# Will this change to a Trainium2 kernel pass its check?

The kernel runs 3 model parts in a row (fastc, vitl, phimoe) on the 8 cores of one Trainium2 chip. It is written with Tile and Bass and kept as a source tree under src/, which a build step joins into one file. The check builds it, runs it in the instruction-level simulator with the race detector on, and compares the outputs with a reference. The source before the change passes.

## The change

~~~diff
--- a/src/common/exchange.py
+++ b/src/common/exchange.py
@@ -1,5 +1,6 @@
 from contextlib import contextmanager
 from concourse import mybir
+from src.common.engines import whole
 from src.common.names import EVERYONE
 class Opened:
     def __init__(self, cc):
@@ -13,11 +14,12 @@
 def opened(m, outs, sends, stream=None):
     with m.tc.collective(replica_groups=EVERYONE, shared_outs=outs, sems=sends, stream=stream) as cc:
         yield Opened(cc)
-def everyone(m, moves, stream=None):
-    with opened(m, [out for out, *_ in moves], len(moves), stream) as cc:
+def aside(m, behind, *moves):
+    with opened(m, [out for out, *_ in moves], len(moves), "aside") as cc:
+        m.nc.gpsimd.keepalive_nop([m.nc.gpsimd.lower_ap(whole(t)) for t in behind])
         cc.send(*moves)
 def in_written_order(m):
-    return m.tc.manual_schedule(engines={mybir.EngineType.Pool})
+    return m.tc.manual_schedule(engines={mybir.EngineType.Pool, mybir.EngineType.SP})
 def to_all(out, src, pattern, **sizes):
     return out, src, "repeat", pattern, sizes or None
 def swap(out, src, pattern, **sizes):
--- a/src/fastc/attend.py
+++ b/src/fastc/attend.py
@@ -1,6 +1,6 @@
 from src.common.attention import Attention
 from src.common.engines import section
-from src.common.exchange import everyone, swap
+from src.common.exchange import swap
 from src.common.warm import keep_warm
 from src.fastc.config import GROUPS, HALO, OWN, ROWS, WINDOW
 from src.fastc.plan import ORDER, ROW_TILES
@@ -40,6 +40,6 @@
         done.act = [f.qT, f.rinv, m.const.half, *f.PT, *m.arena.pairs[2:]]
         done.dve = [f.part, f.top, f.rinv, f.mix_send, m.arena.pairs[0], m.arena.pairs[1], m.arena.pairs[3]]
         done.pool = [f.kT, f.rest, *f.PT]
-def to_owners(m, f):
-    everyone(m, [swap(f.mix_got[:, :, :].rearrange("p g (r c) -> p g r c", c=64), f.mix_send[:, :, :, :], "R p S g c -> S p g R c")])
+def to_owners(f):
+    return swap(f.mix_got[:, :, :].rearrange("p g (r c) -> p g r c", c=64), f.mix_send[:, :, :, :], "R p S g c -> S p g R c")
 
--- a/src/fastc/final.py
+++ b/src/fastc/final.py
@@ -1,5 +1,5 @@
 from src.common.engines import section
-from src.common.exchange import everyone, to_all
+from src.common.exchange import to_all
 from src.common.names import ALU
 from src.common.norms import normalize
 from src.fastc.config import EPS, GROUPS, HALO, OWN, ROWS
@@ -28,9 +28,9 @@
         done.act = [f.hT, m.arena.pairs[3]]
         done.dve = [f.x, f.y0, s.stats, s.mv, s.rstd, s.xn, f.hT, *f.bc.values(), v.bias, v.bv2, v.cols.cols, m.arena.pairs[1], m.arena.pairs[3]]
         done.pool = [s.rstd, s.mv, m.const.half]
-def to_next(m, f, v):
-    everyone(m, [to_all(v.c_all[:, :, :].rearrange("p k (r t) -> p k r t", t=OWN), f.hT[:, :, HALO : HALO + OWN], "R p k t -> S p k R t")])
-def to_rows(m, f, y0_all):
+def to_next(f, v):
+    return to_all(v.c_all[:, :, :].rearrange("p k (r t) -> p k r t", t=OWN), f.hT[:, :, HALO : HALO + OWN], "R p k t -> S p k R t")
+def to_rows(f, y0_all):
     rows = y0_all[:, :].rearrange("(r g p) f -> g r p f", g=2, p=80)
-    everyone(m, [to_all(rows[0], f.y0[HALO:ROWS, 0, :], "R p f -> S R p f"), to_all(rows[1], f.y0[0:80, 1, :], "R p f -> S R p f")], stream="rows")
+    return to_all(rows[0], f.y0[HALO:ROWS, 0, :], "R p f -> S R p f"), to_all(rows[1], f.y0[0:80, 1, :], "R p f -> S R p f")
 
--- a/src/fastc/qkv.py
+++ b/src/fastc/qkv.py
@@ -1,5 +1,5 @@
 from src.common.engines import Banks, section
-from src.common.exchange import in_written_order, opened, swap
+from src.common.exchange import swap
 from src.common.names import ACT, ALU
 from src.common.norms import normalize, turn
 from src.fastc.config import EPS, HALO, OWN, WINDOW
@@ -68,14 +68,10 @@
         act.did(nc.scalar.activation(out=f.rinv[:, 1:2], in_=m.const.half[0:84, 0:1], func=ACT.Exp))
         done.pe = [m.const.ones, f.rows, f.hT, f.wv, m.arena.pairs[2]]
         done.act = [f.va, f.vb, f.rinv, m.const.half, m.arena.pairs[2]]
-def to_heads(m, f):
-    with in_written_order(m):
-        with opened(m, [f.qT[0:64, :], f.kT[0:64, :]], 2) as cc:
-            queries_keys(m, f)
-            cc.send(swap(f.qT[0:64, HALO : HALO + 1280].rearrange("p (r t) -> p r t", t=OWN), f.qk[0:64, :, :], "R p S t -> S p R t"),
-                    swap(f.kT[0:64, :].rearrange("p (r t) -> p r t", t=OWN), f.qk[64:128, :, :], "R p S t -> S p R t"))
-        with opened(m, [f.V[:, :, 0:64]], 2, stream="values") as cc:
-            values(m, f)
-            cc.send(swap(f.V[:, 0:8, 0:64], f.va[:, :, :], "R p S c -> S p R c"),
-                    swap(f.V[:, 8:10, 0:64], f.vb[:, :, :], "R (j p) S c -> S (R p) j c", p=16))
+def to_heads(f):
+    return (swap(f.qT[0:64, HALO : HALO + 1280].rearrange("p (r t) -> p r t", t=OWN), f.qk[0:64, :, :], "R p S t -> S p R t"),
+            swap(f.kT[0:64, :].rearrange("p (r t) -> p r t", t=OWN), f.qk[64:128, :, :], "R p S t -> S p R t"))
+def values_to_heads(f):
+    return (swap(f.V[:, 0:8, 0:64], f.va[:, :, :], "R p S c -> S p R c"),
+            swap(f.V[:, 8:10, 0:64], f.vb[:, :, :], "R (j p) S c -> S (R p) j c", p=16))
 
--- a/src/phimoe/leave.py
+++ b/src/phimoe/leave.py
@@ -1,10 +1,9 @@
 from src.common.engines import section
-from src.common.exchange import everyone, to_all
+from src.common.exchange import to_all
 from src.common.names import ALU
 from src.phimoe.config import OWN, ROWS
 def leave(m, h):
     nc, pe, dve = m.nc, m.pe, m.dve
-    everyone(m, [to_all(h.mix_all[:, :, :], h.mix[:, :], "R p f -> S p R f")])
     with section(m, "ph_leave") as done:
         by_half = h.mix_all[:, :, :].rearrange("p (v a) (h b) -> p a v h b", a=2, b=OWN)
         for a in range(2):
@@ -19,5 +18,8 @@
         dve.did(nc.vector.tensor_tensor(h.y2[:, :], ps, xr, ALU.add))
         done.pe = [h.mixT, h.wo, m.arena.pairs[0]]
         done.dve = [h.mix_all, h.mixT, h.x_all, h.y2, m.arena.pairs[0]]
-    everyone(m, [to_all(h.y2_all[:, :].rearrange("p (r f) -> p r f", f=256), h.y2[:, :], "R p f -> S p R f")])
+def mix_to_all(h):
+    return to_all(h.mix_all[:, :, :], h.mix[:, :], "R p f -> S p R f")
+def y2_to_all(h):
+    return to_all(h.y2_all[:, :].rearrange("p (r f) -> p r f", f=256), h.y2[:, :], "R p f -> S p R f")
 
--- a/src/phimoe/qkv.py
+++ b/src/phimoe/qkv.py
@@ -1,10 +1,11 @@
-from src.common.exchange import everyone, to_all
+from src.common.exchange import to_all
 from src.common.names import ALU
 from src.common.norms import normalize
 from src.phimoe.config import EPS, OWN, ROWS
-def enter(m, v, h, y1_all):
-    everyone(m, [to_all(h.x_all[:, :, :], v.y1[96:128, :], "R p f -> S p R f")])
-    everyone(m, [to_all(y1_all[:, :].rearrange("(r p) f -> r p f", p=128), v.y1[:, :], "R p f -> S R p f")], stream="rows")
+def last_rows(v, h):
+    return to_all(h.x_all[:, :, :], v.y1[96:128, :], "R p f -> S p R f")
+def to_rows(v, y1_all):
+    return to_all(y1_all[:, :].rearrange("(r p) f -> r p f", p=128), v.y1[:, :], "R p f -> S R p f")
 def qkv(m, h):
     nc, pe, act, dve, s = m.nc, m.pe, m.act, m.dve, h.norm
     half = m.pid_dve & 1
--- a/src/schedule.py
+++ b/src/schedule.py
@@ -1,57 +1,79 @@
+from src.common.exchange import aside, in_written_order, opened
 from src.common.names import BF16
 from src.common.stream import Stream
 from src.fastc import attend as fc_attend
 from src.fastc.conv import conv
 from src.fastc.ffn import ffn
 from src.fastc.final import final, to_next, to_rows
-from src.fastc.qkv import to_heads
+from src.fastc.qkv import queries_keys, to_heads, values, values_to_heads
 from src.fastc.start import Meanwhile, load_small, start
 from src.fastc.state import Fastc
 from src.phimoe import attend as ph_attend
-from src.phimoe.leave import leave
+from src.phimoe.leave import leave, mix_to_all, y2_to_all
 from src.phimoe.prepare import prepare
-from src.phimoe.qkv import enter as ph_enter
+from src.phimoe.qkv import last_rows
+from src.phimoe.qkv import to_rows as y1_to_rows
 from src.phimoe.state import Phimoe
 from src.vitl import attend as vl_attend
 from src.vitl.enter import enter
 from src.vitl.fold import Fold
 from src.vitl.mlp import mlp, project
 from src.vitl.state import Vitl
+def fastc(m, f, v, h, stream):
+    start(m, f, stream)
+    with opened(m, [f.qT[0:64, :], f.kT[0:64, :]], 2) as cc:
+        ffn(m, f, f.xin, "f1", f.f1up, f.f1down, Meanwhile(m, f), (0, 3))
+        queries_keys(m, f)
+        cc.send(*to_heads(f))
+    with opened(m, [f.V[:, :, 0:64]], 2, "values") as cc:
+        values(m, f)
+        cc.send(*values_to_heads(f))
+    stream.start(4, 5, 6, behind=(f.kT, f.V))
+    with opened(m, [f.mix_got[:, :, :]], 1) as cc:
+        fc_attend.attend(m, f)
+        cc.send(fc_attend.to_owners(f))
+    load_small(m, f, v, h)
+    stream.start(7, 8, 9, behind=(f.mix_got,))
+    with opened(m, [v.c_all[:, :, :]], 1) as cc:
+        conv(m, f)
+        stream.start(10, 11)
+        ffn(m, f, f.x, "f2", f.f2up, f.f2down, Fold(m, v), (0, 9))
+        final(m, f, v)
+        cc.send(to_next(f, v))
+def vitl(m, f, v, h, stream, y0_all):
+    prepare(m, v, h)
+    stream.start(12, 13, behind=(v.c_all,))
+    aside(m, (v.c_all,), *to_rows(f, y0_all))
+    with opened(m, [v.mix_got[:, :, :]], 1) as cc:
+        enter(m, v)
+        stream.start(14)
+        v.load_late(m, y0_all)
+        vl_attend.attend(m, v)
+        cc.send(vl_attend.to_owners(v))
+    m.nc.sync.dma_start(out=m.outs[0][:, :], in_=y0_all[:, :])
+    project(m, v)
+    with opened(m, [h.x_all[:, :, :]], 1) as cc:
+        stream.start(15)
+        mlp(m, v, h.norm)
+        cc.send(last_rows(v, h))
+    stream.start(16, 17)
+def phimoe(m, v, h, y1_all):
+    aside(m, (h.x_all,), y1_to_rows(v, y1_all))
+    m.nc.sync.dma_start(out=m.outs[1][:, :], in_=y1_all[:, :])
+    with opened(m, [h.mix_all[:, :, :]], 1) as cc:
+        ph_attend.attend(m, h)
+        cc.send(mix_to_all(h))
+    with opened(m, [h.y2_all[:, :]], 1) as cc:
+        leave(m, h)
+        cc.send(y2_to_all(h))
+    m.nc.sync.dma_start(out=m.outs[2][:, :], in_=h.y2_all[:, :])
 def run(m):
-    nc, outs = m.nc, m.outs
-    y0_all = nc.dram_tensor("y0_all", [1280, 512], BF16)
-    y1_all = nc.dram_tensor("y1_all", [1024, 1024], BF16)
+    y0_all = m.nc.dram_tensor("y0_all", [1280, 512], BF16)
+    y1_all = m.nc.dram_tensor("y1_all", [1024, 1024], BF16)
     stream = Stream(m)
     f, v, h = Fastc(m, stream), Vitl(m, stream), Phimoe(m, stream)
-    start(m, f, stream)
-    ffn(m, f, f.xin, "f1", f.f1up, f.f1down, Meanwhile(m, f), (0, 3))
-    to_heads(m, f)
-    stream.start(4, 5, 6, behind=(f.kT, f.V))
-    fc_attend.attend(m, f)
-    fc_attend.to_owners(m, f)
-    load_small(m, f, v, h)
-    stream.start(7, 8, 9, behind=(f.mix_got,))
-    conv(m, f)
-    stream.start(10, 11)
-    ffn(m, f, f.x, "f2", f.f2up, f.f2down, Fold(m, v), (0, 9))
-    final(m, f, v)
-    to_next(m, f, v)
-    prepare(m, v, h)
-    stream.start(12, 13, behind=(v.c_all,))
-    to_rows(m, f, y0_all)
-    enter(m, v)
-    stream.start(14)
-    v.load_late(m, y0_all)
-    nc.sync.dma_start(out=outs[0][:, :], in_=y0_all[:, :])
-    vl_attend.attend(m, v)
-    vl_attend.to_owners(m, v)
-    project(m, v)
-    stream.start(15)
-    mlp(m, v, h.norm)
-    stream.start(16, 17)
-    ph_enter(m, v, h, y1_all)
-    nc.sync.dma_start(out=outs[1][:, :], in_=y1_all[:, :])
-    ph_attend.attend(m, h)
-    leave(m, h)
-    nc.sync.dma_start(out=outs[2][:, :], in_=h.y2_all[:, :])
+    with in_written_order(m):
+        fastc(m, f, v, h, stream)
+        vitl(m, f, v, h, stream, y0_all)
+        phimoe(m, v, h, y1_all)
 
--- a/src/vitl/attend.py
+++ b/src/vitl/attend.py
@@ -1,6 +1,6 @@
 from src.common.attention import Attention
 from src.common.engines import section
-from src.common.exchange import everyone, swap
+from src.common.exchange import swap
 from src.common.names import ACT
 from src.vitl.plan import ORDER
 def items(m, v):
@@ -28,6 +28,6 @@
         done.pe = [v.qT, v.kT, v.V, v.top, m.const.minus, *v.PT, *m.arena.pairs]
         done.act = [v.qT, v.rinv, m.const.half, *v.PT, *m.arena.pairs[2:]]
         done.dve = [v.top, v.rinv, v.mix_send, m.arena.pairs[0], m.arena.pairs[1], m.arena.pairs[3]]
-def to_owners(m, v):
-    everyone(m, [swap(v.mix_got[:, :, :], v.mix_send[:, :, :, :].rearrange("p s h c -> p s (h c)"), "R p S f -> S p R f")])
+def to_owners(v):
+    return swap(v.mix_got[:, :, :], v.mix_send[:, :, :, :].rearrange("p s h c -> p s (h c)"), "R p S f -> S p R f")
 
~~~

## Review

The change calls the collectives from schedule.py, most in opened blocks and two through the new function aside, and puts SP under manual order with Pool. What do opened, send, everyone and in_written_order do in exchange.py before the change?

~~~text
$ cat -n src/common/exchange.py | sed -n '1,24p'
1	from contextlib import contextmanager
2	from concourse import mybir
3	from src.common.names import EVERYONE
4	class Opened:
5	    def __init__(self, cc):
6	        self.cc, self.sems = cc, iter(cc.sems)
7	    def send(self, *moves):
8	        for out, src, kind, pattern, sizes in moves:
9	            sem = next(self.sems)
10	            inc = self.cc.remote_dma_broadcast_einops(out, src, remote_sem=sem, sizes=sizes, **{kind: pattern})
11	            self.cc.wait_inc(sem, inc, acquire=[out])
12	@contextmanager
13	def opened(m, outs, sends, stream=None):
14	    with m.tc.collective(replica_groups=EVERYONE, shared_outs=outs, sems=sends, stream=stream) as cc:
15	        yield Opened(cc)
16	def everyone(m, moves, stream=None):
17	    with opened(m, [out for out, *_ in moves], len(moves), stream) as cc:
18	        cc.send(*moves)
19	def in_written_order(m):
20	    return m.tc.manual_schedule(engines={mybir.EngineType.Pool})
21	def to_all(out, src, pattern, **sizes):
22	    return out, src, "repeat", pattern, sizes or None
23	def swap(out, src, pattern, **sizes):
24	    return out, src, "rearrange", pattern, sizes or None
~~~

Lines 16 to 18 of exchange.py open and send at once, line 20 orders Pool. Where in the libraries are collective and manual_schedule defined?

~~~text
$ grep -rnE 'def (collective|manual_schedule|tile_critical|remote_dma_broadcast_einops|wait_inc|alloc_semaphore|keepalive_nop|lower_ap)|class .*Collective|manual_schedule|shared_outs' lib/concourse
(library or docs, not printed)
~~~

The grep pointed to tile_rust.pyi line 667 for manual_schedule, and to tile.py lines 603 to 952 for the collective context. The other half is memory: at which byte offsets does vitl/state.py place c_all, mix_got, y1 and whatever shares their bytes?

~~~text
$ cat -n src/vitl/state.py | sed -n '1,56p'
1	from src.common.columns import Columns
2	from src.common.engines import section
3	from src.common.names import BF16, F32
4	from src.common.norms import NormScratch
5	from src.common.stream import RING_AT, SLOT
6	from src.vitl.config import (B_DOWN, B_O, C_ALL, COLS, HID, HT, KT, MIX_GOT, MIX_SEND, MIXT, NORM, OWN, PT, QT, SMALL,
7	                             V, X1, XB, XR, Y1)
8	class Vitl:
9	    def __init__(self, m, stream):
10	        at, i = m.arena.at, m.ins
11	        keys = ["g_a", "b_a", "g_m", "b_m", "b_up", "b_q", "b_k"]
12	        self.cols = Columns(m, "vl", [(k, i["vitl_" + k]) for k in keys], COLS)
13	        self.ba16 = at("vl_ba16", [128, 8], BF16, SMALL)
14	        self.bias = at("vl_bias", [128, 2], F32, SMALL + 32)
15	        self.bv = at("vl_bv", [1, 128], BF16, SMALL + 64)
16	        self.bv2 = at("vl_bv2", [1, 128], BF16, SMALL + 320)
17	        self.top = at("vl_top", [128, 16], BF16, COLS + 608)
18	        self.rinv = at("vl_rinv", [128, 4], F32, COLS + 640)
19	        self.c_all = at("vl_c_all", [128, 4, 1280], BF16, C_ALL)
20	        self.qT = at("vl_qT", [128, 2, 1024], BF16, QT)
21	        self.kT = at("vl_kT", [128, 2, 1024], BF16, KT)
22	        self.V = at("vl_V", [128, 8, 2, 66], BF16, V)
23	        self.PT = [at(f"vl_PT{j}", [128, 8, 256], BF16, PT + 4096 * j) for j in range(2)]
24	        self.mix_send = at("vl_mix_send", [128, 8, 2, 64], BF16, MIX_SEND)
25	        self.mix_got = at("vl_mix_got", [128, 8, 128], BF16, MIX_GOT)
26	        self.mixT = at("vl_mixT", [128, 8, 128], BF16, MIXT)
27	        self.xr = at("vl_xr", [128, 512], BF16, XR)
28	        self.b_o = at("vl_b_o", [1, 1024], BF16, B_O)
29	        self.b_down = at("vl_b_down", [128, 1024], BF16, B_DOWN)
30	        self.x = at("vl_x", [128, 1, 1024], F32, X1)
31	        self.xb = at("vl_xb", [128, 1024], F32, XB)
32	        self.norm = NormScratch(m, "vl_n", 128, 1, 1024, NORM)
33	        self.hT = at("vl_hT", [128, 8, 128], BF16, HT)
34	        self.hid = at("vl_hid", [128, 32, 128], BF16, HID)
35	        self.y1 = at("vl_y1", [128, 1024], BF16, Y1)
36	        self.raw, self.folded = (stream.place(n, 6, b, k, 384) for n, b, k in (("vl_raw", 0, 8), ("vl_folded", 6144, 4)))
37	        self.low = at("vl_low", [128, 384], F32, RING_AT + 6 * SLOT + 9216)
38	        stream.load("vl_raw", 6, self.raw, [(self.raw[:, :, 128 * j : 128 * j + 128], i["vitl_w_" + k].rearrange("(k p) n -> p k n", p=128))
39	                                            for j, k in enumerate("qkv")])
40	        self.wo = stream.add("vl_wo", 7, 0, i["vitl_w_o"])
41	        self.up = [stream.add(f"vl_up{j}", 8 + j, 0, i["vitl_w_up"][:, j * 1024 : (j + 1) * 1024]) for j in range(4)]
42	        self.down = [stream.add(f"vl_down{j}", 12 + j, 0, i["vitl_w_down"][j * 1024 : (j + 1) * 1024, :]) for j in range(4)]
43	    def load(self, m, done):
44	        self.cols.load(m, done, m.nc.sync)
45	        in_bv = m.tc.alloc_semaphore("in_vl_bv")
46	        m.nc.sync.dma_start(out=self.bv[:, :], in_=m.ins["vitl_b_v"].unsqueeze(0)).then_inc(in_bv, 16)
47	        done.more[(in_bv, 16)] = [self.bv]
48	    def load_late(self, m, y0_all):
49	        q, i, in_b, in_xr = m.nc.sync, m.ins, m.tc.alloc_semaphore("in_vl_b"), m.tc.alloc_semaphore("in_xr")
50	        with section(m, "vl_load_late") as done:
51	            self.load_late_in(q, i, in_b, in_xr, done, m, y0_all)
52	    def load_late_in(self, q, i, in_b, in_xr, done, m, y0_all):
53	        q.dma_start(out=self.b_o[:, :], in_=i["vitl_b_o"].unsqueeze(0)).then_inc(in_b, 16)
54	        q.dma_start(out=self.b_down[:, :], in_=i["vitl_b_down"].unsqueeze(0).to_broadcast([128, 1024])).then_inc(in_b, 16)
55	        q.dma_start(out=self.xr[:, :], in_=y0_all[m.ds(m.pid * OWN + 256, OWN), :]).then_inc(in_xr, 16)
56	        done.more.update({(in_b, 32): [self.b_o, self.b_down], (in_xr, 16): [self.xr, y0_all]})
~~~

At which byte offsets does phimoe/state.py place x_all, mix_all, y2_all and whatever shares their bytes?

~~~text
$ cat -n src/phimoe/state.py | sed -n '1,55p'
1	from src.common.columns import Columns
2	from src.common.names import BF16, F32
3	from src.common.norms import NormScratch
4	from src.common.stream import RING, RING_AT, SLOT
5	from src.phimoe.config import COLS, IDENT32, MASK, MIX_ALL, MIX_ORD, NORM, OWN, ROWS, SMALL, X_ALL, Y2, Y2_ALL
6	class Phimoe:
7	    def __init__(self, m, stream):
8	        at, i = m.arena.at, m.ins
9	        self.cols = Columns(m, "ph", [(k, i["phimoe_" + k]) for k in ("g_a", "b_a")], COLS, spare=2)
10	        self.ident32 = at("ident32", [128, 128], F32, IDENT32)
11	        self.mask = at("ph_mask", [64, OWN], F32, MASK)
12	        self.tiles16 = at("ph_tiles16", [OWN, 4, OWN], BF16, MASK + 64)
13	        self.rot = at("ph_rot", [128, 128], BF16, MASK + 192)
14	        fixed = RING_AT + RING * SLOT
15	        self.keys, self.values = (at("ph_" + n, [128, OWN, 2, 128], BF16, fixed + b) for n, b in (("keys", 0), ("values", 8192)))
16	        self.x_all = at("ph_x_all", [ROWS, 8, 1024], BF16, X_ALL)
17	        self.norm = NormScratch(m, "ph_n", ROWS, 1, 1024, NORM)
18	        self.next, self.m_at = SMALL, at
19	        place = self.small
20	        self.xT = place("ph_xT", [128, 8, OWN], BF16)
21	        self.scaled = place("ph_scaled", [128, 2, 8, OWN], F32)
22	        self.hT = place("ph_hT", [128, 2, 8, OWN], BF16)
23	        self.raw = place("ph_raw", [128, 5, OWN], BF16)
24	        self.qk = place("ph_qk", [128, 5, OWN], BF16)
25	        self.v_new = place("ph_v_new", [OWN, 128], BF16)
26	        self.sT = place("ph_sT", [128, 2, 64], F32)
27	        self.s_new = place("ph_s_new", [64, OWN], F32)
28	        self.P = place("ph_P", [64, 272], F32)
29	        self.Pn = place("ph_Pn", [64, 272], BF16)
30	        self.PT = place("ph_PT", [128, 2, 64], BF16)
31	        self.PT_new = place("ph_PT_new", [OWN, 64], BF16)
32	        self.stats = place("ph_stats", [64, 8], F32)
33	        self.mix = place("ph_mix", [128, 64], BF16)
34	        assert self.next <= X_ALL
35	        self.mix_all = at("ph_mix_all", [128, 8, 64], BF16, MIX_ALL)
36	        self.mixT = at("ph_mixT", [128, 16, ROWS], BF16, MIX_ORD)
37	        self.y2 = at("ph_y2", [ROWS, 256], BF16, Y2)
38	        self.y2_all = at("ph_y2_all", [ROWS, 2048], BF16, Y2_ALL)
39	        self.wq = stream.add("ph_wq", 16, 0, i["phimoe_w_q"])
40	        self.wk, self.wv, self.wo = (stream.add("ph_w" + c, 17, b, i["phimoe_w_" + c]) for c, b in (("k", 0), ("v", 4096), ("o", 8192)))
41	    def small(self, name, shape, dtype):
42	        size = 4 if dtype == F32 else 2
43	        for n in shape[1:]:
44	            size *= n
45	        self.next, at = self.next + (size + 31) // 32 * 32, self.next
46	        return self.m_at(name, shape, dtype, at)
47	    def load(self, m, done):
48	        q, i = m.nc.sync, m.ins
49	        for t, k in ((self.keys, "phimoe_k_past"), (self.values, "phimoe_v_past")):
50	            sem = m.tc.alloc_semaphore("in_" + k)
51	            for b in range(0, OWN, 8):
52	                q.dma_start(out=t[:, b : b + 8, :, :], in_=i[k][b : b + 8, 0, :, :].rearrange("b (t p) e -> p b t e", p=128)).then_inc(sem, 16)
53	            done.more[(sem, 32)] = [t]
54	        r = self.cols.n - 2
55	        self.cols.load(m, done, q, [(self.cols.rows[r + j : r + j + 1, c : c + 64], i[k]) for j, k in enumerate(("phimoe_cos", "phimoe_sin")) for c in (0, 64)])
~~~

The state files named offsets by constants. What numbers do the config constants, such as C_ALL, MIX_GOT, X_ALL and Y2_ALL, hold?

~~~text
$ grep -rnE '^[A-Z][A-Z0-9_, ]+ = |^ORDER' src
src/main.py:3:EIGHT, HEADS = ("core_a", "core_b", "hbm"), ("core_a", "core_b")
src/vitl/config.py:1:TOKENS, WIDTH, HIDDEN, HEADS = 1024, 1024, 4096, 16
src/vitl/config.py:2:FIRST = 256
src/vitl/config.py:3:OWN = 128
src/vitl/config.py:4:EPS = 1e-5
src/vitl/config.py:5:SLOPE = 1.702
src/vitl/config.py:6:COLS, SMALL = 208896, 209920
src/vitl/config.py:7:PT, Y1, V, MIX_SEND, MIX_GOT, MIXT, XR, B_O, X1, QT, KT, C_ALL = (
src/vitl/config.py:9:HID = 2048
src/vitl/config.py:10:XB, B_DOWN, NORM, HT = 31744, 35840, 37888, 40064 + 32
src/vitl/plan.py:1:ORDER = "mmm r" + "e e m e r e" + "e v m e v m e r e" * 6 + "e v e v e e" + "v v"
src/common/arena.py:2:SLAB_BYTES = 212_000
src/common/arena.py:3:BANK = 512
src/common/stream.py:3:SLOT = 16384
src/common/stream.py:4:RING = 8
src/common/stream.py:5:RING_AT = 61440
src/common/names.py:2:BF16 = mybir.dt.bfloat16
src/common/names.py:3:F32 = mybir.dt.float32
src/common/names.py:4:ACT = mybir.ActivationFunctionType
src/common/names.py:5:ALU = mybir.AluOpType
src/common/names.py:6:AXIS_X = mybir.AxisListType.X
src/common/names.py:7:EVERYONE = [list(range(8))]
src/phimoe/config.py:1:ROWS, WIDTH = 32, 2048
src/phimoe/config.py:2:OWN = 16
src/phimoe/config.py:3:EPS = 1e-6
src/phimoe/config.py:4:SCALE = 0.088388348
src/phimoe/config.py:5:COLS, IDENT32, MASK = 210496, 210944, 211456
src/phimoe/config.py:6:SMALL, X_ALL = 12288, 18432
src/phimoe/config.py:7:MIX_ALL, MIX_ORD, Y2, Y2_ALL, NORM = 34816, 35840, 36864, 43008, 47104
src/build.py:13:SRC = Path(__file__).resolve().parent
src/build.py:14:NAME = (SRC / "NAME").read_text().strip()
src/build.py:15:FUNCS = (ast.FunctionDef, ast.AsyncFunctionDef, ast.Lambda)
src/build.py:16:COMPS = (ast.ListComp, ast.SetComp, ast.DictComp, ast.GeneratorExp)
src/build.py:155:LOADED = {}
src/fastc/config.py:1:TOKENS, WIDTH, HIDDEN, HEADS = 1280, 512, 2048, 8
src/fastc/config.py:2:OWN, HALO = 160, 4
src/fastc/config.py:3:ROWS, GROUPS = 84, 2
src/fastc/config.py:4:WINDOW = ROWS * GROUPS
src/fastc/config.py:5:EPS = 1e-5
src/fastc/config.py:6:TAPS = 9
(46 lines in all)
~~~

The grep gave phimoe X_ALL 18432, MIX_ALL 34816 and Y2_ALL 43008, but the values of vitl's multi-line constants stand on vitl/config.py line 8. What values do PT, Y1, MIX_GOT, X1 and C_ALL hold there?

~~~text
$ cat -n src/vitl/config.py | sed -n '6,10p'
6	COLS, SMALL = 208896, 209920
7	PT, Y1, V, MIX_SEND, MIX_GOT, MIXT, XR, B_O, X1, QT, KT, C_ALL = (
8	    2048, 10240, 13952, 18432, 20480, 22528, 24576, 25600, 27648, 43008, 47104, 51200)
9	HID = 2048
10	XB, B_DOWN, NORM, HT = 31744, 35840, 37888, 40064 + 32
~~~

Lines 8 and 10 of vitl/config.py put vl_x at 27648 and XB at 31744, while ph_x_all runs from 18432 for 8*1024*2 = 16384 bytes to 34816. Which of those vitl tensors does mlp still touch inside the opened x_all block?

~~~text
$ cat -n src/vitl/mlp.py | sed -n '1,70p'
1	from src.common.engines import Banks, section
2	from src.common.names import ACT, ALU
3	from src.common.norms import normalize, turn
4	from src.common.warm import keep_warm
5	from src.vitl.config import EPS, SLOPE
6	def turn_mix(m, v):
7	    nc, ticks = m.nc, []
8	    for i, line in enumerate((m.act, m.dve)):
9	        ps = m.arena.bank16(6 + i)[:, 0:512]
10	        for j in range(4):
11	            t = nc.tensor.transpose(ps[:, 128 * j : 128 * j + 128], v.mix_got[:, 4 * i + j, :], m.const.ident[:, :])
12	        line.wait(m.pe.did(t))
13	        out = v.mixT[:, 4 * i : 4 * i + 4, :].rearrange("p k t -> p (k t)")
14	        ticks.append(line.did(nc.scalar.copy(out=out, in_=ps) if line is m.act else nc.vector.tensor_copy(out=out, in_=ps)))
15	    return ticks
16	def add_mix(m, v):
17	    nc, pe, dve = m.nc, m.pe, m.dve
18	    mixT, ready = turn_mix(m, v), []
19	    for c in range(2):
20	        ps, cols = m.arena.bank(4 + c), slice(512 * c, 512 * c + 512)
21	        nc.tensor.matmul(ps, lhsT=m.const.ones[0:1, 0:128], rhs=v.b_o[:, cols], start=True, stop=False)
22	        for k in range(8):
23	            pe.wait(mixT[k // 4])
24	            last = nc.tensor.matmul(ps, lhsT=v.mixT[:, k, :], rhs=v.wo[:, k, cols], start=False, stop=k == 7)
25	        dve.wait(pe.did(last))
26	        ready.append(dve.did(nc.vector.tensor_tensor(v.x[:, 0, cols], ps, v.xr[:, :], ALU.add)))
27	    return ready
28	def project(m, v):
29	    nc, pool, s = m.nc, m.pool, v.norm
30	    with section(m, "vl_project") as done:
31	        keep_warm(m, 12)
32	        ready = add_mix(m, v)
33	        xn = normalize(m, v.x, s, EPS, [ready])
34	        b = v.cols.at["b_up"]
35	        pool.did(nc.gpsimd.tensor_scalar(v.cols.cols[:, b : b + 32], v.cols.cols[:, b : b + 32], SLOPE, None, ALU.mult))
36	        pool.wait(ready[1])
37	        pool.did(nc.gpsimd.tensor_tensor(v.xb[:, :], v.x[:, 0, :], v.b_down[:, :], ALU.add))
38	        turn(m, s, v.hT, (6, 7), xn, lambda k: v.cols("g_m", k), lambda k: v.cols("b_m", k), warm=(9,))
39	        done.pe = [v.mix_got, m.const.ident, m.const.ones, v.b_o, v.mixT, v.wo, s.xn, m.arena.pairs[0], m.arena.pairs[2], m.arena.pairs[3]]
40	        done.act = [v.mixT, v.hT, v.cols.cols, m.arena.pairs[3]]
41	        done.dve = [v.mixT, v.hT, v.cols.cols, v.x, v.xr, s.stats, s.mv, s.rstd, s.xn, m.arena.pairs[2], m.arena.pairs[3]]
42	        done.pool = [s.rstd, s.mv, m.const.half, v.cols.cols, v.x, v.xb, v.b_down]
43	def mlp(m, v, next_norm):
44	    nc, pe, act, dve = m.nc, m.pe, m.act, m.dve
45	    with section(m, "vl_mlp") as done:
46	        next_norm.clear(m)
47	        banks, hid = Banks(m, (0, 1, 2, 3)), []
48	        for t in range(32):
49	            b = banks.take()
50	            ps = m.arena.bank(b)[:, 0:128]
51	            for k in range(8):
52	                last = nc.tensor.matmul(ps, lhsT=v.up[t // 8][:, k, t % 8 * 128 : t % 8 * 128 + 128], rhs=v.hT[:, k, :], start=k == 0, stop=k == 7)
53	            act.wait(pe.did(last))
54	            if t % 8 == 7 and t < 24:
55	                done.more[pe.now()] = [v.up[t // 8]]
56	            hid.append(act.did(nc.scalar.activation(out=v.hid[:, t, :], in_=ps, func=ACT.Silu, scale=SLOPE, bias=v.cols("b_up", t))))
57	            banks.give(b, hid[t])
58	        for t in range(32):
59	            pe.wait(hid[t])
60	            for c in range(2):
61	                last = nc.tensor.matmul(m.arena.bank(4 + c), lhsT=v.hid[:, t, :], rhs=v.down[t // 8][:, t % 8, 512 * c : 512 * c + 512], start=t == 0, stop=t == 31)
62	        act.did(nc.scalar.activation(out=v.rinv[:, 0:1], in_=m.const.half[:, 0:1], func=ACT.Exp))
63	        dve.wait(pe.did(last))
64	        for c in range(2):
65	            cols = slice(512 * c, 512 * c + 512)
66	            dve.did(nc.vector.scalar_tensor_tensor(v.y1[:, cols], m.arena.bank(4 + c), 1 / SLOPE, v.xb[:, cols], ALU.mult, ALU.add))
67	        done.pe = [v.up[3], *v.down, v.hT, v.hid, *m.arena.pairs[0:3]]
68	        done.act = [v.hid, v.rinv, m.const.half, v.cols.cols, m.arena.pairs[0], m.arena.pairs[1]]
69	        done.dve = [v.y1, v.xb, m.arena.pairs[2]]
70	        done.pool = [next_norm.mv]
~~~

Line 66 of mlp.py reads v.xb, bytes 31744 to 35840, inside the opened block whose x_all ends at 34816, so 3072 bytes are shared; stream.start(15) lies there too. At which tile.py lines do the collective and its ready signal stand?

~~~text
$ grep -rnE '    def collective\(|signal\(|inside the (block|collective|context)|after the ready|lazy|peers? (may|can|write)|barrier_signals' lib/concourse/tile.py
(library or docs, not printed)
~~~

The grep pointed to tile.py lines 2266 for the method and 2436 to 2527 for the signals. What do the lines that create the signal give it as outputs, and when is it traced?

~~~text
$ cat -n lib/concourse/tile.py | sed -n '2430,2509p'
(library or docs, not printed)
~~~

Tile.py lines 2481 to 2492 trace the first signal at block entry and, except for HBM pairs, release the shared APs there; the read lines had no check on overlaps used later. What do the docs say of a local access between the ready signal and the arrival?

~~~text
$ grep -rnE 'shared_outs|release=|race detector|races? (are|is)|remote (write|race)|vector clock|happens-before' docs
(library or docs, not printed)
~~~

The docs grep pointed to 02-tile.md lines 87 and 180; line 87 counts other cores' writes into a tile among the users that Tile does not see, and wants the tile named by the signal that lets them in, or in shared_outs. What do the docs say manual_schedule does to an engine's order?

~~~text
$ grep -rnE 'manual_schedule|keepalive_nop' docs/trainium-docs/programming-models
(library or docs, not printed)
~~~

Line 184 of 02-tile.md says that inside a manual_schedule region a listed engine issues in written order with Tile adding data waits, so Pool issues the x_all signal before mlp's Pool work. The c_all window is open still: does fold.py, run inside it, touch bytes 51200 to 61440?

~~~text
$ cat -n src/vitl/fold.py | sed -n '1,39p'
1	from src.common.names import ALU
2	class Fold:
3	    def __init__(self, m, v):
4	        self.m, self.v = m, v
5	    def before(self):
6	        self.cols = self.v.cols.turn(self.m, 5, line=self.m.act)
7	    def emit(self):
8	        m, v, nc, dve, pool, c = self.m, self.v, self.m.nc, self.m.dve, self.m.pool, self.v.cols
9	        t = self.cols
10	        for k in range(4):
11	            dve.wait(t)
12	            dve.wait(dve.did(nc.vector.tensor_scalar(v.low[:, :], v.raw[:, k, :], c("g_a", k), None, ALU.mult)))
13	            t = dve.did(nc.vector.scalar_tensor_tensor(v.folded[:, k, :], v.raw[:, 4 + k, :], c("g_a", 4 + k), v.low[:, :], ALU.mult, ALU.add))
14	        a = c.at["b_a"]
15	        dve.did(nc.vector.tensor_copy(out=v.ba16[:, :], in_=c.cols[:, a : a + 8]))
16	        g = nc.gpsimd
17	        pool.did(g.memset(v.qT[:, :, :], 0.0))
18	        pool.did(g.tensor_scalar(v.kT[:, :, :], m.const.ones[:, 0:1].unsqueeze(2).to_broadcast([128, 2, 1024]), m.const.ident[:, 64:65], None, ALU.mult))
19	        pool.did(g.memset(v.V[:, :, :, 64:65], 1.0))
20	    def last(self, done):
21	        v = self.v
22	        done.pe += [v.cols.rows]
23	        done.act += [v.cols.cols, self.m.arena.pairs[2]]
24	        done.dve += [v.low, v.raw, v.folded, v.cols.cols, v.ba16]
25	        done.pool += [v.qT, v.kT, v.V, self.m.const.ones, self.m.const.ident]
26	def fold_bias(m, v):
27	    nc, pe, dve, c = m.nc, m.pe, m.dve, v.cols
28	    ps = m.arena.bank(2)
29	    for j in range(2):
30	        for k in range(8):
31	            t = nc.tensor.matmul(ps[:, j : j + 1], lhsT=v.raw[:, k, 128 * j : 128 * j + 128], rhs=v.ba16[:, k : k + 1], start=k == 0, stop=k == 7)
32	    dve.wait(pe.did(t))
33	    a = c.at["b_q"]
34	    dve.did(nc.vector.tensor_tensor(v.bias[:, :], ps[:, 0:2], c.cols[:, a : a + 2], ALU.add))
35	    ps = m.arena.bank(3)[0:1, 0:128]
36	    for k in range(8):
37	        nc.tensor.matmul(ps, lhsT=v.ba16[:, k : k + 1], rhs=v.raw[:, k, 256:384], start=k == 0, stop=False)
38	    dve.wait(pe.did(nc.tensor.matmul(ps, lhsT=m.const.ones[0:1, 0:1], rhs=v.bv[:, :], start=False, stop=True)))
39	    dve.did(nc.vector.tensor_copy(out=v.bv2[:, :], in_=ps))
~~~

Fold.py lines 17 and 18 write qT and kT, 43008 to 51200, below c_all, so Fold's named tensors do not enter c_all. As for xb, mlp.py line 37 writes it, line 66 reads it, lines 42 and 69 declare it. The question for the run: does the check report this read against a remote x_all write as a data race?

## Verdict

1. The change opens the collectives, but for the two in aside, before the work that makes their sources. Tile.py lines 2481 to 2492 trace the first ready signal at entry and, except for HBM pairs, release the shared outputs with it; inside the manual_schedule region Pool issues in written order (02-tile.md line 184).
2. x_all covers 18432 to 18432+8*1024*2 = 34816, partitions 0 to 31. xb covers 31744 to 31744+1024*4 = 35840, all partitions. They share 31744 to 34816.
3. mlp.py line 37 writes xb in project, before the entry. Line 66 reads it on DVE at the end of mlp, now inside the block. Before, phimoe/qkv.py line 6 opened and sent after mlp, so the signal waited for that read.
4. Now a peer's send needs its own y1 and the entry signals, which precede the read. Slots 6 and 7 (30720 to 34816) are the ones that reach xb. Nothing read orders those remote writes behind a slower core's line 66.
5. Closed: Fold's qT and kT end at 51200, where c_all begins.
6. Open: conv.py, final.py and enter.py were not read through, nor phimoe/attend.py; a Pool or SP cycle was not worked through. These weigh less.
7. The x_all write against the xb read is likely reported as a data race.

Forecast: data race.

## The check

~~~text
tile_stack_fastc_vitl_phimoe.py: 35 modules, 1361 lines
E   concourse.bass_interp.WorkerRaceCondition: Worker process crashed during simulation: 1 (exit code 1), 2 (exit code 1), 3 (exit code 1), 4 (exit code 1), 5 (exit code 1), 6 (exit code 1), 8 (exit code 1)
E   Worker 1 raised bass_rust.RaceCondition: Multi-core race on timed_kernel/ph_x_all_209: prior op issued by core 0, current op issued by core 6 (detected on core 0)
E   WRITE(timed_kernel/ph_x_all_209) without proper synchronization with prior op READ(timed_kernel/vl_xb_181) which is core 0 DVE instruction #266, but this WRITE is only synchronized with core 0 DVE instructions through #265.
E   Prior Instruction I-3152 : DVE TensorScalarPtr wait:S[DMAHOSTGEN1_88]>=64 out=[dt.bfloat16@timed_kernel/vl_y1_188_set:[[1024, 128], [1, 512]]] in=[dt.float32@banks45_set:[[1024, 128], [1, 512]], 0.5875440658049353, dt.float32@timed_kernel/vl_xb_181_set:[[1024, 128], [1, 512]]] op0=AluOpType.mult reverse0=False op1=AluOpType.add reverse1=False apply_transpose=False is_tensor_scalar_addr=False is_scalar_tensor_tensor=True is_tensor_tensor_scan=False negate_second_output=False  update:S[did_dve]++1 layer=timed_kernel
E   Current Instruction I-3161 :  PL RemoteDMABroadcastHostgenTriggerAnt wait:S[monotonic_255]>=R[Pool_monotonic_255_cnt] out=[dt.bfloat16@timed_kernel/ph_x_all_209_set:[[8192, 32], [1, 8192]]] in=[dt.bfloat16@timed_kernel/vl_y1_188_set+98304:[[1024, 32], [1, 1024]]] contiguous_bytes=2048 remote_sem=124 remote_sem_name=collective_1_88 local_sem_update=SyncUpdate(sync_type='semaphore', id=156, ant_name='DMAHOSTGEN0_88', update_mode='sem-add-imm', update_value=16, update_reg=None) src_stride_d=0 src_stride_i=262144 src_stride_j=0 dst_stride_s=2048 dst_stride_i=262144 dst_stride_j=0 dim_i=32 dim_j=1 dst_shared=False cce=0 cce_dtype=0 replica_group_size=8 port_peer_only=False  layer=timed_kernel
E   Prior READ AP: PhysicalAccessPattern(ap=[[1024, 128], [1, 512]], offset=0, dtype=dt.float32, dynamic_ap_info=None, memref='timed_kernel/vl_xb_181', memsetref='timed_kernel/vl_xb_181_set', shape_register=None, bass_ap=None)
E   Current WRITE AP: PhysicalAccessPattern(ap=[[8192, 32], [1, 1024]], offset=6144, dtype=dt.bfloat16, dynamic_ap_info=None, memref='timed_kernel/ph_x_all_209', memsetref='timed_kernel/ph_x_all_209_set', shape_register=None, bass_ap=None)
E   Shadow view of prior READ:1790
E   Shadow view of current WRITE:1794
E   Prior Instruction Traceback:
E     File "test_sim_stack_fastc_vitl_phimoe.py", line 1161, in test_tile_stack_fastc_vitl_phimoe
E       _rtest()
E     File "test_sim_stack_fastc_vitl_phimoe.py", line 867, in test_tile_stack_fastc_vitl_phimoe
E       _ret = tile_stack_fastc_vitl_phimoe_kernel(tc, ins, outs)
E     File "src/main.py:12, in tile_stack_fastc_vitl_phimoe_kernel
E       schedule__run(common_machine__Machine(tc, ins, outs))
E     File "src/schedule.py:77, in schedule__run
E       schedule__vitl(m, f, v, h, stream, y0_all)
E     File "src/schedule.py:57, in schedule__vitl
E       vitl_mlp__mlp(m, v, h.norm)
E     File "src/vitl/mlp.py:66, in vitl_mlp__mlp
E       dve.did(nc.vector.scalar_tensor_tensor(v.y1[:, cols], m.arena.bank(4 + c), 1 / vitl_config__SLOPE, v.xb[:, cols], common_names__ALU.mult, common_names__ALU.add))
E   Current Instruction Traceback:
E     File "test_sim_stack_fastc_vitl_phimoe.py", line 1161, in test_tile_stack_fastc_vitl_phimoe
E       _rtest()
E     File "test_sim_stack_fastc_vitl_phimoe.py", line 867, in test_tile_stack_fastc_vitl_phimoe
E       _ret = tile_stack_fastc_vitl_phimoe_kernel(tc, ins, outs)
E     File "src/main.py:12, in tile_stack_fastc_vitl_phimoe_kernel
E       schedule__run(common_machine__Machine(tc, ins, outs))
E     File "src/schedule.py:77, in schedule__run
E       schedule__vitl(m, f, v, h, stream, y0_all)
E     File "src/schedule.py:58, in schedule__vitl
E       cc.send(phimoe_qkv__last_rows(v, h))
E     File "src/common/exchange.py:11, in send
E       inc = self.cc.remote_dma_broadcast_einops(out, src, remote_sem=sem, sizes=sizes, **{kind: pattern})
E     File "concourse/tile.py", line 989, in remote_dma_broadcast_einops
E     File "concourse/bass.py", line 830, in remote_dma_broadcast_einops
E   (The other workers' errors are in this exception's `raised`, and on stderr.)
1 failed
~~~

## Finding the cause

The check named mlp.py line 66's xb read on core 0 against core 6's x_all write, so the answer is a data race. Which other lines of src/ place tensors, so that a free home of 4096 bytes for xb, such as 43008 to 47104, can be tested?

~~~text
$ grep -rnE '\bat\(|m_at\(|place\(|NormScratch\(|Columns\(' src
src/vitl/state.py:12:        self.cols = Columns(m, "vl", [(k, i["vitl_" + k]) for k in keys], COLS)
src/vitl/state.py:13:        self.ba16 = at("vl_ba16", [128, 8], BF16, SMALL)
src/vitl/state.py:14:        self.bias = at("vl_bias", [128, 2], F32, SMALL + 32)
src/vitl/state.py:15:        self.bv = at("vl_bv", [1, 128], BF16, SMALL + 64)
src/vitl/state.py:16:        self.bv2 = at("vl_bv2", [1, 128], BF16, SMALL + 320)
src/vitl/state.py:17:        self.top = at("vl_top", [128, 16], BF16, COLS + 608)
src/vitl/state.py:18:        self.rinv = at("vl_rinv", [128, 4], F32, COLS + 640)
src/vitl/state.py:19:        self.c_all = at("vl_c_all", [128, 4, 1280], BF16, C_ALL)
src/vitl/state.py:20:        self.qT = at("vl_qT", [128, 2, 1024], BF16, QT)
src/vitl/state.py:21:        self.kT = at("vl_kT", [128, 2, 1024], BF16, KT)
src/vitl/state.py:22:        self.V = at("vl_V", [128, 8, 2, 66], BF16, V)
src/vitl/state.py:23:        self.PT = [at(f"vl_PT{j}", [128, 8, 256], BF16, PT + 4096 * j) for j in range(2)]
src/vitl/state.py:24:        self.mix_send = at("vl_mix_send", [128, 8, 2, 64], BF16, MIX_SEND)
src/vitl/state.py:25:        self.mix_got = at("vl_mix_got", [128, 8, 128], BF16, MIX_GOT)
src/vitl/state.py:26:        self.mixT = at("vl_mixT", [128, 8, 128], BF16, MIXT)
src/vitl/state.py:27:        self.xr = at("vl_xr", [128, 512], BF16, XR)
src/vitl/state.py:28:        self.b_o = at("vl_b_o", [1, 1024], BF16, B_O)
src/vitl/state.py:29:        self.b_down = at("vl_b_down", [128, 1024], BF16, B_DOWN)
src/vitl/state.py:30:        self.x = at("vl_x", [128, 1, 1024], F32, X1)
src/vitl/state.py:31:        self.xb = at("vl_xb", [128, 1024], F32, XB)
src/vitl/state.py:32:        self.norm = NormScratch(m, "vl_n", 128, 1, 1024, NORM)
src/vitl/state.py:33:        self.hT = at("vl_hT", [128, 8, 128], BF16, HT)
src/vitl/state.py:34:        self.hid = at("vl_hid", [128, 32, 128], BF16, HID)
src/vitl/state.py:35:        self.y1 = at("vl_y1", [128, 1024], BF16, Y1)
src/vitl/state.py:36:        self.raw, self.folded = (stream.place(n, 6, b, k, 384) for n, b, k in (("vl_raw", 0, 8), ("vl_folded", 6144, 4)))
src/vitl/state.py:37:        self.low = at("vl_low", [128, 384], F32, RING_AT + 6 * SLOT + 9216)
src/common/arena.py:10:    def at(self, name, shape, dtype, offset):
src/common/stream.py:13:        t = self.place(name, slot, inner, src.shape[0] // 128, src.shape[1])
src/common/stream.py:16:    def place(self, name, slot, inner, k, n):
src/common/stream.py:17:        return self.m.arena.at(name, [128, k, n], BF16, RING_AT + (slot % RING) * SLOT + inner)
src/common/consts.py:5:        self.ident = at("ident", [128, 128], BF16, offset)
src/common/consts.py:6:        self.minus = at("minus", [128, 128], BF16, offset + 256)
src/common/consts.py:7:        self.ones = at("ones", [128, 512], BF16, offset + 512)
src/common/consts.py:8:        self.half = at("half", [128, 8], F32, offset + 1536)
src/common/columns.py:11:        self.rows = m.arena.at(name + "_rows", [rows, 128], BF16, offset)
src/common/columns.py:12:        self.cols = m.arena.at(name + "_cols", [128, rows], F32, offset + 256)
src/common/attention.py:11:        for c in order.replace(" ", ""):
src/common/norms.py:8:        self.stats = m.arena.at(name + "_stats", [rows, groups, self.parts, 6], F32, offset)
src/common/norms.py:10:        self.mv = m.arena.at(name + "_mv", [128, groups, 2], F32, offset)
src/common/norms.py:11:        self.rstd = m.arena.at(name + "_rstd", [128, groups], F32, offset + 32)
(110 lines in all)
~~~

The first 40 of 110 lines show qT alone named at QT, 43008 to 47104, among vitl's tensors, and scratch placed by norms.py. Which bytes do vitl's scratch from 37888 and phimoe's scratch from 47104 take, and could either meet that range?

~~~text
$ cat -n src/common/norms.py | sed -n '1,63p'
1	from src.common.names import ACT, ALU, BF16, F32
2	from src.common.warm import keep_warm
3	class NormScratch:
4	    def __init__(self, m, name, rows, groups, width, offset):
5	        self.rows, self.groups, self.width = rows, groups, width
6	        self.parts = max(1, width // 512)
7	        n = groups * self.parts * 6 * 4
8	        self.stats = m.arena.at(name + "_stats", [rows, groups, self.parts, 6], F32, offset)
9	        offset += (n + 31) // 32 * 32
10	        self.mv = m.arena.at(name + "_mv", [128, groups, 2], F32, offset)
11	        self.rstd = m.arena.at(name + "_rstd", [128, groups], F32, offset + 32)
12	        self.xn = m.arena.at(name + "_xn", [rows, groups, width], BF16, offset + 64)
13	    def clear(self, m):
14	        return m.pool.did(m.nc.gpsimd.memset(self.mv[:, :, :], 1.0))
15	def normalize(m, x, s, eps, ready=(None, None)):
16	    nc, dve, pool = m.nc, m.dve, m.pool
17	    w = s.width // s.parts
18	    var = []
19	    for g in range(s.groups):
20	        for c in range(s.parts):
21	            dve.wait(ready[g][c] if isinstance(ready[g], list) else ready[g])
22	            t = dve.did(nc.vector.bn_stats(out=s.stats[:, g, c, :], in_=x[:, g, c * w : (c + 1) * w]))
23	        dve.wait(t)
24	        dve.wait(dve.did(nc.vector.bn_aggr(out=s.mv[0 : s.rows, g, :], in_=s.stats[:, g, :, :])))
25	        var.append(dve.did(nc.vector.tensor_scalar(s.mv[0 : s.rows, g, 1:2], s.mv[0 : s.rows, g, 1:2], eps, None, ALU.add)))
26	    root = []
27	    for g in range(s.groups):
28	        pool.wait(var[g])
29	        root.append(pool.did(nc.gpsimd.tensor_tensor(s.rstd[:, g : g + 1], s.mv[:, g, 1:2], m.const.half[:, 0:1], ALU.pow)))
30	    out = []
31	    for g in range(s.groups):
32	        dve.wait(root[g])
33	        out.append(dve.did(nc.vector.tensor_scalar(s.xn[:, g, :], x[:, g, :], s.mv[0 : s.rows, g, 0:1], s.rstd[0 : s.rows, g : g + 1], ALU.subtract, ALU.mult)))
34	    return out
35	def turn(m, s, out, banks, xn, gain=None, bias=None, func=ACT.Identity, warm=(0, 0)):
36	    nc, pe = m.nc, m.pe
37	    n = s.groups * s.rows
38	    per = s.width // 256
39	    assert per * n <= 1024
40	    turned = {}
41	    for g in range(s.groups):
42	        keep_warm(m, warm[g])
43	        pe.wait(xn[g])
44	        for i, b in enumerate(banks):
45	            for j in range(per):
46	                k = i * per + j
47	                to = m.arena.bank16(b)[:, j * n + g * s.rows : j * n + (g + 1) * s.rows]
48	                last = nc.tensor.transpose(to, s.xn[:, g, k * 128 : (k + 1) * 128], m.const.ident[0 : s.rows, 0 : s.rows])
49	            turned[i] = pe.did(last)
50	    ticks = []
51	    for i, b in enumerate(banks):
52	        by_act = i == 0 or func != ACT.Identity
53	        line = m.act if by_act else m.dve
54	        line.wait(turned[i])
55	        for j in range(per):
56	            k = i * per + j
57	            src = m.arena.bank16(b)[:, j * n : (j + 1) * n]
58	            if by_act:
59	                t = nc.scalar.activation(out=out[:, k, :], in_=src, func=func, scale=gain(k), bias=bias(k))
60	            else:
61	                t = nc.vector.tensor_scalar(out[:, k, :], src, gain(k), bias(k), ALU.mult, ALU.add)
62	        ticks.append(line.did(t))
63	    return ticks
~~~

Norms.py lines 7 to 12 end vitl's scratch at 37888+64+64+2048 = 40064 and start phimoe's at 47104, outside 43008 to 47104. The question for this run: with xb in the bytes of vitl's qT, does the early x_all block pass, and does another block fail after it?

The message names core 0's DVE read of vl_xb at mlp.py line 66 and core 6's write of ph_x_all, issued at the send on schedule.py line 58. x_all spans 18432 to 34816 and xb 31744 to 35840, so the blocks from ranks 6 and 7 land on xb. The change put the entry of h.x_all ahead of mlp; the ready signal goes out at entry and covers project's write of xb, but not the later read. So core 6's write was not ordered behind core 0's read of xb. The patch keeps the early entry and moves xb to 43008 to 47104, the bytes of vl_qT, which project and mlp do not name. y2_all lies there too, but its entry follows mlp.

~~~diff
--- a/src/vitl/config.py
+++ b/src/vitl/config.py
@@ -7,5 +7,5 @@
 PT, Y1, V, MIX_SEND, MIX_GOT, MIXT, XR, B_O, X1, QT, KT, C_ALL = (
     2048, 10240, 13952, 18432, 20480, 22528, 24576, 25600, 27648, 43008, 47104, 51200)
 HID = 2048
-XB, B_DOWN, NORM, HT = 31744, 35840, 37888, 40064 + 32
+XB, B_DOWN, NORM, HT = 43008, 35840, 37888, 40064 + 32
 
~~~

The kernel likely passes: mlp's named tensors then share no byte with x_all, the project section likely waits for vl_attend's declared qT reads, and y2_all's ready signal comes after the xb read. A failure in a later phimoe block stays possible.

~~~text
tile_stack_fastc_vitl_phimoe.py: 35 modules, 1361 lines
Relative error of output 0 in the simulator: 4.113e-03
Relative error of output 1 in the simulator: 4.798e-03
Relative error of output 2 in the simulator: 5.650e-03
1 passed
~~~

## Why

In the changed src/schedule.py, the block for ph_x_all opens before mlp and sends after it, so the DVE read of vl_xb at src/vitl/mlp.py line 66 is now written behind that entry; before the change, entry and send both followed mlp. x_all spans bytes 18432 to 34816 and xb spanned 31744 to 35840, so they shared 31744 to 34816. The race detector reported core 6's write of ph_x_all against that read, DVE instruction #266 on core 0; the write was synchronized only through #265. Moving XB to 43008, with the early entry kept, was the sole edit, and the check passed. That isolates the shared bytes; no run moved the entry alone.

To carry away: mlp's read of xb held ahead of x_all's entry or with no byte shared, and raced behind the entry with bytes shared.

Read before the verdict: src/common/exchange.py:1-24, src/vitl/state.py:1-56, src/phimoe/state.py:1-55, src/vitl/config.py:6-10, src/vitl/mlp.py:1-70, lib/concourse/tile.py:2430-2509, src/vitl/fold.py:1-39.
